# Will this change to a Trainium2 kernel pass its check?

The kernel runs 3 model parts in a row (beit, qwen317, starcoder3) on the 8 cores of one Trainium2 chip. It is written with Tile and Bass and kept as a source tree under src/, which a build step joins into one file. The check builds it, runs it in the instruction-level simulator with the race detector on, and compares the outputs with a reference. The source before the change passes.

## The change

~~~diff
--- a/src/common/exchange.py
+++ b/src/common/exchange.py
@@ -15,13 +15,14 @@
         assert engines.bit_count() == ENGINES[rank], (arm, rank)
         for out, src in sends:
             k.nc.gpsimd.remote_dma(out(rank), src, k.sem[landed], k.sem["first_sent"], pid=first % CORES, routing_id=arm.pa.rid, dma_engine_mask=engines)
-def first_waits(k, engine, landed, count, sent=0):
+def first_waits(k, engine, landed, sent=0):
     for arm in engine.switch_core_id(n=128):
         rank = arm.logical % CORES
         if sent:
             engine.wait_ge(k.sem["first_sent"], sent * ENGINES[rank])
         if rank == 0:
-            engine.wait_ge(k.sem[landed], count * FIRST)
+            for name, count in landed.items():
+                engine.wait_ge(k.sem[name], count * FIRST)
         elif not sent:
             engine.nop()
 
--- a/src/main.py
+++ b/src/main.py
@@ -31,6 +31,11 @@
 LOCAL = [*stream.names(), *counts.SEMS, *consts.SEMS, *b_load.SEMS, *b_fold.SEMS, *b_ln1.SEMS, *b_attn.SEMS, *b_oproj.SEMS, *b_mlp.SEMS, *b_tail.SEMS,
          *q_load.SEMS, *q_qkv.SEMS, *q_attn.SEMS, *q_oproj.SEMS, *mlp.SEMS, *s_norm.SEMS, *s_mlp.SEMS]
 REMOTE = [*b_attn.REMOTE, *b_oproj.REMOTE, *b_mlp.REMOTE, *b_tail.REMOTE, *q_oproj.REMOTE, *mlp.REMOTE, *s_norm.REMOTE, *s_mlp.REMOTE]
+def store(k, n):
+    for a in range(2):
+        out = k.outs[n][a * 128 : (a + 1) * 128, :].rearrange("(r q) (j c) -> j q r c", q=16, j=8)
+        for j in range(8):
+            k.nc.sync.dma_start(out=out[j], in_=k.sb(f"y{n}_sb")[16 * j : 16 * j + 16, a, :, :])
 def tile_stack_beit_qwen317_starcoder3_kernel(tc, ins, outs):
     nc = tc.nc
     base = -(-nc.sbuf_base // 32) * 32
@@ -42,8 +47,6 @@
             plan.place(part)
         k = Kit(tc, ins, outs, plan)
         k.y0_all = nc.dram_tensor("y0_all", [640, 1024], BF)
-        k.y1_all = nc.dram_tensor("y1_all", [256, 2048], BF)
-        k.y2_all = nc.dram_tensor("y2_all", [256, 3072], BF)
         k.sem = sems.take(tc, LOCAL, REMOTE)
         used = [n for n in plan.tensors if n not in (*second.FIRST_USED, *third.FIRST_USED)]
         end1, end2, end3 = (k.sem[f"end{n}"] for n in (1, 2, 3))
@@ -54,20 +57,21 @@
             first.act(k)
             first.dve(k)
             first.pool(k)
-        with tc.tile_critical(name="hidden", done={(end2, 1): k.memory(second.USED), (end2, 2): [k.y0_all[:, :], k.y1_all[:, :]]}):
+        with tc.tile_critical(name="hidden", done={(end2, 1): k.memory(n for n in second.USED if n != "y1_sb"), (end2, 2): [k.y0_all[:, :], k.sb("y1_sb")[:]]}):
             second.sp(k)
             second.pe(k)
             second.act(k)
             second.dve(k)
             second.pool(k)
-        nc.sync.dma_start(out=outs[1][:, :], in_=k.y1_all[:, :])
         with tc.If(rank == 0):
-            nc.sync.dma_start(out=outs[0][:, :], in_=k.y0_all[:, :])
-        with tc.tile_critical(name="last", done={(end3, 1): [*k.memory(third.USED), k.y2_all[:, :]]}):
+            nc.sync.dma_start(out=outs[0][:, :], in_=k.y0_all[:, :], max_dma_last_dim=1024)
+            store(k, 1)
+        with tc.tile_critical(name="last", done={(end3, 1): k.memory(third.USED)}):
             third.sp(k)
             third.pe(k)
             third.act(k)
             third.dve(k)
             third.pool(k)
-        nc.sync.dma_start(out=outs[2][:, :], in_=k.y2_all[:, :])
+        with tc.If(rank == 0):
+            store(k, 2)
 
--- a/src/qwen/plan.py
+++ b/src/qwen/plan.py
@@ -17,7 +17,7 @@
     wide, _ = stack(ACTS, ("q_h_all", (128, 2, 8, 256), BF), ("q_h2_all", (128, 2, 8, 256), BF))
     turned = stack(ACTS + 8_192, ("q_hT0", (128, 16, 128), BF))[0] + stack(ACTS + 30_720, ("q_hT1", (128, 16, 128), BF))[0]
     part, _ = stack(ACTS + 30_720, ("q_part", (128, 2, 2048), BF))
-    acts, end = stack(ACTS + 40_960, ("q_x1T", (128, 2, 256), F32), ("q_h2T", (128, 2, 256), BF), ("q_y1T", (128, 2, 256), BF), ("q_y1", (128, 2, 256), BF),
+    acts, end = stack(ACTS + 40_960, ("q_x1T", (128, 2, 256), F32), ("q_h2T", (128, 2, 256), BF), ("q_y1T", (128, 2, 384), BF), ("q_y1", (128, 2, 256), BF),
                       *mlp.ROWS, ("r_sq", (128, 2, 256), F32), ("r_g", (128, 2, 384), F32), ("r_tok", (128, 2, 64), F32), ("r_rs", (128, 2, 16), F32),
                       ("s_mom", (128, 2, 48), F32), ("s_h", (128, 2, 384), BF))
     assert end <= ACTS + 58_880, end - ACTS
--- a/src/sections/second.py
+++ b/src/sections/second.py
@@ -7,7 +7,7 @@
 from src.star import mlp as s_mlp
 from src.star import norm as s_norm
 Q, S = q_mlp.M, s_mlp.M
-FIRST_USED = ("q_recv", "q_y1T", "q_y1", "m_hid", "m_silu", "s_mom", "s_t", "s_h", "s_h_all", "s_wup", "s_wdown", "s_bd", "s_res", "s_part", "s_recv")
+FIRST_USED = ("q_recv", "q_y1T", "q_y1", "m_hid", "m_silu", "s_mom", "s_t", "s_h", "s_h_all", "s_wup", "s_wdown", "s_bd", "s_res", "s_part", "s_recv", "s_xa", "s_xb", "s_xr", "y1_sb")
 USED = (*FIRST_USED, "b_y0", "ident", "pick", "ones32", "twos32", "eps5", "eps6", "warm", "vecs2", "q_h2_all", "q_wgu", "q_wdown", "q_part", "q_x1T",
         "r_sq", "r_g", "r_tok", "r_rs")
 def pe(k):
@@ -59,11 +59,13 @@
     q_mlp.up_dve(k, 4)
     s_norm.moments_dve(k, 0)
     s_norm.norm_dve(k, 0)
+    s_norm.order_dve(k, 0)
     q_mlp.up_dve(k, 5)
     mlp.down_dve(k, Q, 1)
     s_norm.out_dve(k, 1)
     s_norm.moments_dve(k, 1)
     s_norm.norm_dve(k, 1)
+    s_norm.order_dve(k, 1)
     mlp.down_dve(k, S, 0)
 def pool(k):
     b_tail.rows_pool(k)
@@ -82,8 +84,6 @@
     for name, count in (("m_ed", 7), ("m_ea", 7), ("f_p", 6)):
         sp.wait_ge(k.sem[name], count)
     sp.nop().then_inc(k.sem["end2"], 1)
-    exchange.first_waits(k, sp, "y0_in", 5)
-    for name, count in (("y1_in", 64),):
-        sp.wait_ge(k.sem[name], count)
+    exchange.first_waits(k, sp, {"y0_in": 5, "y1_in": 2})
     sp.nop().then_inc(k.sem["end2"], 1)
 
--- a/src/sections/third.py
+++ b/src/sections/third.py
@@ -1,9 +1,9 @@
 from src.common import exchange, mlp
 from src.star import mlp as s_mlp
 S = s_mlp.M
-FIRST_USED = ("s_y2",)
-USED = ("spread", "vecs2", "m_hid", "s_h_all", "s_wup", "s_wdown", "s_part", "s_recv", "s_res", "s_y2")
-SENDS = {"a_sent": 5, "h_sent": 4, "d_sent": 5, "y_sent": 4, "p_sent": 6, "sent": 14}
+FIRST_USED = ("s_y2", "y2_sb")
+USED = ("spread", "vecs2", "m_hid", "s_h_all", "s_wup", "s_wdown", "s_part", "s_recv", "s_res", *FIRST_USED)
+SENDS = {"a_sent": 5, "h_sent": 4, "d_sent": 5, "y_sent": 4, "p_sent": 6, "sent": 4}
 def pe(k):
     s_mlp.up_pe(k, 3)
     s_mlp.up_pe(k, 4)
@@ -25,10 +25,8 @@
     s_mlp.rows_pool(k, 1)
 def sp(k):
     sp = k.nc.sync
-    for a in range(2):
-        sp.wait_ge(k.sem[f"y2_in{a}"], 48)
     for name, n in SENDS.items():
         sp.wait_ge(k.sem[name], n * exchange.SENT)
-    exchange.first_waits(k, sp, "y0_in", 5, sent=5)
+    exchange.first_waits(k, sp, {"y2_in": 2}, sent=9)
     sp.nop().then_inc(k.sem["end3"], 1)
 
--- a/src/star/load.py
+++ b/src/star/load.py
@@ -3,7 +3,7 @@
 from src.qwen.load import END as QWEN_END
 WUP = QWEN_END
 BDOWN = WUP + CHUNKS
-WDOWN = BDOWN + 3
+WDOWN = BDOWN + 1
 END = WDOWN + 2 * CHUNKS
 def loads(k):
     out = []
@@ -11,9 +11,8 @@
     for c in range(CHUNKS):
         at = slice(c * CHUNK, (c + 1) * CHUNK)
         out.append((k.sb("s_wup")[:, :, at], up[:, :, at], free))
-    bias = k.ins["starcoder3_b_down"][:].rearrange("(n j c) -> n j c", n=3, j=8)
-    for n in range(3):
-        out.append((k.sb("s_bd")[:, n, :], bias[n].unsqueeze(1).to_broadcast([8, 16, 128]), None))
+    bias = k.ins["starcoder3_b_down"][:].rearrange("(j c) -> j c", j=8)
+    out.append((k.sb("s_bd")[:], bias.unsqueeze(1).to_broadcast([8, 16, 384]), None))
     down = rows(k, "starcoder3_w_down")
     windows = (("m_u", 4), ("p_in0", 16)), (("m_u", 6), ("h3_in0", 16)), (("p_in1", 16),)
     for m in range(2 * CHUNKS):
--- a/src/star/mlp.py
+++ b/src/star/mlp.py
@@ -5,8 +5,8 @@
 from src.star import load
 from src.star.config import FT
 SEMS = ("z_b", "z_p", "z_y")
-REMOTE = ("y2_in0", "y2_in1")
-PLACES = 3
+REMOTE = ("y2_in",)
+BLOCK = 384
 class M:
     down, down_load, part, recv = "s_wdown", load.WDOWN, "s_part", "s_recv"
     unit, half, first, chunks, sent = 6, 2, 8, 6, 64
@@ -32,31 +32,23 @@
     op.then_inc(s["m_h"], 1)
 def bias_pool(k, a):
     nc, s = k.nc.gpsimd, k.sem
-    for n in range(PLACES):
-        stream.landed(k, nc, load.BDOWN + n)
-    nc.wait_ge(s["f_rows"], a + 1)
-    for n in range(PLACES):
-        y1 = k.sb("q_y1")[:, a, n % 2 * 128 : n % 2 * 128 + 128]
-        nc.tensor_tensor(k.sb("s_res")[:, a, n, :], y1, k.sb("s_bd")[:, n, :], ADD).then_inc(s["z_b"], 1)
+    stream.landed(k, nc, load.BDOWN)
+    nc.wait_ge(s["f_rows"], 2 * a + 2)
+    nc.tensor_tensor(k.sb("s_res")[:, a, :], k.sb("s_xr")[:, a, :], k.sb("s_bd")[:], ADD).then_inc(s["z_b"], 1)
 def sum_pe(k, a):
     nc, s, recv = k.nc.tensor, k.sem, k.sb("s_recv")[:, a, :]
     nc.wait_ge(s[f"p_in{2 + a}"], exchange.LANDED)
     nc.wait_ge(*((s["z_y"], 1) if a else (s["f_d"], 12)))
-    for n in range(PLACES):
-        for j in range(8):
-            sel = k.sb("spread")[:, 112 - 16 * j : 240 - 16 * j]
-            at = (8 * n + j) * 128
-            mm = nc.matmul(k.bank(3)[:, n * 128 : (n + 1) * 128], sel, recv[:, at : at + 128], start=j == 0, stop=j == 7)
+    for j in range(8):
+        sel = k.sb("spread")[:, 112 - 16 * j : 240 - 16 * j]
+        mm = nc.matmul(k.bank(3)[:, 0:BLOCK], sel, recv[:, j * BLOCK : (j + 1) * BLOCK], start=j == 0, stop=j == 7)
     mm.then_inc(s["z_p"], 1)
 def rows_dve(k, a):
     nc, s = k.nc.vector, k.sem
-    nc.wait_ge(s["z_b"], PLACES * (a + 1))
+    nc.wait_ge(s["z_b"], a + 1)
     nc.wait_ge(s["z_p"], a + 1)
-    ps = k.bank(3)[:, 0 : PLACES * 128].rearrange("p (n c) -> p n c", n=PLACES)
-    nc.tensor_tensor(k.sb("s_y2")[:, a, :, :], ps, k.sb("s_res")[:, a, :, :], ADD).then_inc(s["z_y"], 1)
+    nc.tensor_tensor(k.sb("s_y2")[:, a, :], k.bank(3)[:, 0:BLOCK], k.sb("s_res")[:, a, :], ADD).then_inc(s["z_y"], 1)
 def rows_pool(k, a):
     k.nc.gpsimd.wait_ge(k.sem["z_y"], a + 1)
-    for n in range(PLACES):
-        out = k.y2_all[a * 128 : (a + 1) * 128, n * 1024 : (n + 1) * 1024]
-        exchange.spread(k, out, k.sb("s_y2")[:, a, n, :], "R (j q) c -> S (R q) (j c)", f"y2_in{a}", "sent", q=16)
+    exchange.to_first(k, [(lambda rank: k.sb("y2_sb")[:, a, rank, :], k.sb("s_y2")[:, a, :])], "y2_in")
 
--- a/src/star/norm.py
+++ b/src/star/norm.py
@@ -3,15 +3,16 @@
 from src.common.counts import ROOT_STAR, STAT_STAR
 from src.common.kit import ACT, ADD, FREE, MUL, SUB
 from src.star.config import D, FT, WRAP
-SEMS = ("f_p", "f_d", "f_sq", "f_rows")
+SEMS = ("f_p", "f_d", "f_sq", "f_x", "f_rows")
 REMOTE = ("h3_in0", "h3_in1", "y1_in")
+ROWS, RES = 256, 384
 def sum_pe(k, a):
     nc, s = k.nc.tensor, k.sem
     nc.wait_ge(s[f"p_in{a}"], exchange.LANDED)
     nc.wait_ge(*((s["f_d"], 4) if a else (s["root"], ROOT_STAR)))
     rows.add_up(k, k.bank(3), k.sb("q_recv")[:, a, :], WRAP).then_inc(s["f_p"], 1)
 def out_dve(k, a):
-    nc, s, y1 = k.nc.vector, k.sem, k.sb("q_y1T")[:, a, :]
+    nc, s, y1 = k.nc.vector, k.sem, k.sb("q_y1T")[:, a, 0:256]
     nc.wait_ge(s["f_p"], 3 * a + 1)
     nc.tensor_tensor(y1, k.bank(3)[:, 0:256], k.sb("q_x1T")[:, a, :], ADD).then_inc(s["f_d"], 1)
     nc.wait_ge(s["f_d"], 8 * a + 1)
@@ -23,15 +24,21 @@
 def out_act(k, a):
     nc, s = k.nc.scalar, k.sem
     nc.wait_ge(s["f_d"], 8 * a + 1)
-    nc.activation(k.sb("r_sq")[:, a, :], k.sb("q_y1T")[:, a, :], ACT.Square).then_inc(s["f_sq"], 1)
+    nc.activation(k.sb("r_sq")[:, a, :], k.sb("q_y1T")[:, a, 0:256], ACT.Square).then_inc(s["f_sq"], 1)
+def order_dve(k, a):
+    nc, s, y1 = k.nc.vector, k.sem, k.sb("q_y1T")[:, a, :]
+    nc.tensor_copy(y1[:, 256:384], y1[:, 0:128]).then_inc(s["f_x"], 1)
+    if a:
+        nc.wait_ge(s["f_rows"], 2)
+    nc.tensor_copy(k.sb("s_xa")[:].rearrange("p (t j q) -> p t j q", t=2, q=16), y1[:, 0:256].rearrange("p (j t q) -> p t j q", t=2, q=16))
+    nc.wait_ge(s["f_x"], 2 * a + 1)
+    nc.tensor_copy(k.sb("s_xb")[:].rearrange("p (t j q) -> p t j q", t=3, q=16), y1.rearrange("p (j t q) -> p t j q", t=3, q=16)).then_inc(s["f_x"], 1)
 def rows_pe(k, a):
-    nc, s = k.nc.tensor, k.sem
-    nc.wait_ge(s["f_d"], 8 * a + 1)
-    if a:
-        nc.wait_ge(s["f_rows"], a)
-    for n in range(2):
-        at = slice(n * 128, (n + 1) * 128)
-        t = nc.transpose(k.bank_bf(2)[:, at], k.sb("q_y1T")[:, a, at], k.sb("ident")[:])
+    nc, s, ps = k.nc.tensor, k.sem, k.bank_bf(2)
+    nc.wait_ge(s["f_x"], 2 * a + 2)
+    for n in range(5):
+        src = k.sb("s_xa")[:, n * 128 : (n + 1) * 128] if n < 2 else k.sb("s_xb")[:, (n - 2) * 128 : (n - 1) * 128]
+        t = nc.transpose(ps[:, n * 128 : (n + 1) * 128], src, k.sb("ident")[:])
     t.then_inc(s["f_p"], 1)
 def total_pe(k, a):
     nc, s, tok = k.nc.tensor, k.sem, k.sb("r_tok")[:, a, :]
@@ -41,12 +48,11 @@
 def rows_act(k, a):
     nc, s = k.nc.scalar, k.sem
     nc.wait_ge(s["f_p"], 3 * a + 3)
-    nc.activation(k.sb("q_y1")[:, a, :], k.bank_bf(2)[:, 0:256], ACT.Copy).then_inc(s["f_rows"], 1)
+    nc.activation(k.sb("q_y1")[:, a, :], k.bank_bf(2)[:, 0:ROWS], ACT.Copy).then_inc(s["f_rows"], 1)
+    nc.activation(k.sb("s_xr")[:, a, :], k.bank_bf(2)[:, ROWS : ROWS + RES], ACT.Copy).then_inc(s["f_rows"], 1)
 def rows_pool(k, a):
-    k.nc.gpsimd.wait_ge(k.sem["f_rows"], a + 1)
-    for n in range(2):
-        out = k.y1_all[a * 128 : (a + 1) * 128, n * 1024 : (n + 1) * 1024]
-        exchange.spread(k, out, k.sb("q_y1")[:, a, n * 128 : (n + 1) * 128], "R (j q) c -> S (R q) (j c)", "y1_in", "sent", q=16)
+    k.nc.gpsimd.wait_ge(k.sem["f_rows"], 2 * a + 1)
+    exchange.to_first(k, [(lambda rank: k.sb("y1_sb")[:, a, rank, :], k.sb("q_y1")[:, a, :])], "y1_in")
 def moments_dve(k, a):
     nc, s, ps = k.nc.vector, k.sem, k.bank(3)
     mean, sq, var = (k.sb("s_mom")[:, a, n * 16 : (n + 1) * 16] for n in range(3))
@@ -61,7 +67,7 @@
     nc.wait_ge(s["f_d"], 8 * a + 4)
     nc.activation(k.sb("r_rs")[:, a, :], k.sb("s_mom")[:, a, 32:48], ACT.Sqrt, bias=k.sb("eps5")[:]).then_inc(s["root"], 1)
 def norm_dve(k, a):
-    nc, s, rs, y1 = k.nc.vector, k.sem, k.sb("r_rs")[:, a, :], k.sb("q_y1T")[:, a, :]
+    nc, s, rs, y1 = k.nc.vector, k.sem, k.sb("r_rs")[:, a, :], k.sb("q_y1T")[:, a, 0:256]
     t, g, h = k.sb("s_t")[:, a, :], k.sb("r_g")[:, a, :], k.sb("s_h")[:, a, :]
     nc.tensor_tensor(rows.tiles(t), rows.tiles(y1), rows.each_tile(k.sb("s_mom")[:, a, 0:16], WRAP), SUB).then_inc(s["f_d"], 1)
     nc.wait_ge(s["root"], ROOT_STAR + a + 1)
--- a/src/star/plan.py
+++ b/src/star/plan.py
@@ -2,12 +2,15 @@
 from src.common.kit import BF, F32
 from src.common.layout import ACTS, W1, W2
 def plan():
-    up, end = stack(W1, ("s_wup", (128, 24, 768), BF), ("s_bd", (128, 3, 128), BF), ("s_res", (128, 2, 3, 128), F32))
+    up, end = stack(W1, ("s_wup", (128, 24, 768), BF), ("s_bd", (128, 384), BF), ("s_res", (128, 2, 384), F32),
+                    ("s_xa", (128, 256), BF), ("s_xb", (128, 384), BF), ("s_xr", (128, 2, 384), BF))
     assert end <= W2
-    recv, end = stack(W2 + 8_192, ("s_recv", (128, 2, 3072), BF), ("s_y2", (128, 2, 3, 128), BF), ("s_t", (128, 2, 256), F32))
+    recv, end = stack(W2 + 8_192, ("s_recv", (128, 2, 3072), BF), ("s_y2", (128, 2, 384), BF), ("s_t", (128, 2, 256), F32))
     assert end <= W2 + 24_576
     down, _ = stack(W2 + 24_576, ("s_wdown", (128, 6, 3072), BF))
+    outs, end = stack(W2 + 73_728, ("y1_sb", (128, 2, 8, 256), BF), ("y2_sb", (128, 2, 8, 384), BF))
+    assert end <= ACTS
     wide, end = stack(ACTS + 16_384, ("s_h_all", (128, 2, 8, 384), BF), ("s_part", (128, 2, 3072), BF))
     assert end == ACTS + 40_960
-    return up + recv + down + wide
+    return up + recv + down + outs + wide
 
~~~

## Review

The change moves y1 and y2 from DRAM spreads to SBUF tiles on the first core and adds reordering copies. How do the remote sends in src/common/exchange.py count their arrivals, and what do LANDED, FIRST, SENT and ENGINES hold?

~~~text
$ cat -n src/common/exchange.py | sed -n '1,26p'
1	from concourse.replica_groups import get_dma_mask_from_physical, logical_to_physical_core_id
2	from src.common.kit import CORES
3	LANDED, SENT = 16, 16
4	ENGINES = (16, 16, 16, 16, 8, 8, 8, 8)
5	FIRST = sum(ENGINES)
6	def spread(k, out, src, pattern, landed, sent, **sizes):
7	    k.nc.gpsimd.remote_dma_broadcast_einops(out, src, k.sem[landed], k.sem[sent], repeat=pattern, sizes=sizes or None)
8	def scatter(k, out, src, pattern, landed, sent, **sizes):
9	    k.nc.gpsimd.remote_dma_broadcast_einops(out, src, k.sem[landed], k.sem[sent], rearrange=pattern, sizes=sizes or None)
10	def to_first(k, sends, landed):
11	    for arm in k.nc.gpsimd.switch_core_id(n=128):
12	        rank = arm.logical % CORES
13	        first = logical_to_physical_core_id(arm.logical - rank, arm.node_id_4)
14	        engines = get_dma_mask_from_physical(arm.pa.phys, first)
15	        assert engines.bit_count() == ENGINES[rank], (arm, rank)
16	        for out, src in sends:
17	            k.nc.gpsimd.remote_dma(out(rank), src, k.sem[landed], k.sem["first_sent"], pid=first % CORES, routing_id=arm.pa.rid, dma_engine_mask=engines)
18	def first_waits(k, engine, landed, count, sent=0):
19	    for arm in engine.switch_core_id(n=128):
20	        rank = arm.logical % CORES
21	        if sent:
22	            engine.wait_ge(k.sem["first_sent"], sent * ENGINES[rank])
23	        if rank == 0:
24	            engine.wait_ge(k.sem[landed], count * FIRST)
25	        elif not sent:
26	            engine.nop()
~~~

For each send made by all ranks the first core awaits FIRST, the sum of ENGINES, and each sender counts ENGINES of its rank on first_sent. What are the present waits and writes of q_y1T, f_d, f_rows and f_p in src/star/norm.py?

~~~text
$ cat -n src/star/norm.py | sed -n '1,80p'
1	from src.common import exchange, rows
2	from src.common.consts import column
3	from src.common.counts import ROOT_STAR, STAT_STAR
4	from src.common.kit import ACT, ADD, FREE, MUL, SUB
5	from src.star.config import D, FT, WRAP
6	SEMS = ("f_p", "f_d", "f_sq", "f_rows")
7	REMOTE = ("h3_in0", "h3_in1", "y1_in")
8	def sum_pe(k, a):
9	    nc, s = k.nc.tensor, k.sem
10	    nc.wait_ge(s[f"p_in{a}"], exchange.LANDED)
11	    nc.wait_ge(*((s["f_d"], 4) if a else (s["root"], ROOT_STAR)))
12	    rows.add_up(k, k.bank(3), k.sb("q_recv")[:, a, :], WRAP).then_inc(s["f_p"], 1)
13	def out_dve(k, a):
14	    nc, s, y1 = k.nc.vector, k.sem, k.sb("q_y1T")[:, a, :]
15	    nc.wait_ge(s["f_p"], 3 * a + 1)
16	    nc.tensor_tensor(y1, k.bank(3)[:, 0:256], k.sb("q_x1T")[:, a, :], ADD).then_inc(s["f_d"], 1)
17	    nc.wait_ge(s["f_d"], 8 * a + 1)
18	    tok = k.sb("r_tok")[:, a, :].rearrange("p (h s q) -> p s h q", h=2, q=16)
19	    halves = y1.rearrange("p (h n q) -> p h q n", h=2, q=16)
20	    nc.tensor_reduce(tok[:, 0, :, :], halves, axis=FREE, op=ADD)
21	    nc.wait_ge(s["f_sq"], a + 1)
22	    nc.tensor_reduce(tok[:, 1, :, :], k.sb("r_sq")[:, a, :].rearrange("p (h n q) -> p h q n", h=2, q=16), axis=FREE, op=ADD).then_inc(s["stat"], 1)
23	def out_act(k, a):
24	    nc, s = k.nc.scalar, k.sem
25	    nc.wait_ge(s["f_d"], 8 * a + 1)
26	    nc.activation(k.sb("r_sq")[:, a, :], k.sb("q_y1T")[:, a, :], ACT.Square).then_inc(s["f_sq"], 1)
27	def rows_pe(k, a):
28	    nc, s = k.nc.tensor, k.sem
29	    nc.wait_ge(s["f_d"], 8 * a + 1)
30	    if a:
31	        nc.wait_ge(s["f_rows"], a)
32	    for n in range(2):
33	        at = slice(n * 128, (n + 1) * 128)
34	        t = nc.transpose(k.bank_bf(2)[:, at], k.sb("q_y1T")[:, a, at], k.sb("ident")[:])
35	    t.then_inc(s["f_p"], 1)
36	def total_pe(k, a):
37	    nc, s, tok = k.nc.tensor, k.sem, k.sb("r_tok")[:, a, :]
38	    nc.wait_ge(s["stat"], STAT_STAR + a + 1)
39	    nc.matmul(k.bank(3)[:, 256:288], k.sb("twos32")[:].to_broadcast([128, 128]), tok[:, 0:32], start=True, stop=False)
40	    nc.matmul(k.bank(3)[:, 256:288], k.sb("ones32")[:].to_broadcast([128, 128]), tok[:, 32:64], start=False, stop=True).then_inc(s["f_p"], 1)
41	def rows_act(k, a):
42	    nc, s = k.nc.scalar, k.sem
43	    nc.wait_ge(s["f_p"], 3 * a + 3)
44	    nc.activation(k.sb("q_y1")[:, a, :], k.bank_bf(2)[:, 0:256], ACT.Copy).then_inc(s["f_rows"], 1)
45	def rows_pool(k, a):
46	    k.nc.gpsimd.wait_ge(k.sem["f_rows"], a + 1)
47	    for n in range(2):
48	        out = k.y1_all[a * 128 : (a + 1) * 128, n * 1024 : (n + 1) * 1024]
49	        exchange.spread(k, out, k.sb("q_y1")[:, a, n * 128 : (n + 1) * 128], "R (j q) c -> S (R q) (j c)", "y1_in", "sent", q=16)
50	def moments_dve(k, a):
51	    nc, s, ps = k.nc.vector, k.sem, k.bank(3)
52	    mean, sq, var = (k.sb("s_mom")[:, a, n * 16 : (n + 1) * 16] for n in range(3))
53	    nc.wait_ge(s["f_p"], 3 * a + 2)
54	    nc.tensor_scalar(mean, ps[:, 256:272], 1.0 / D, 0.0, MUL, ADD).then_inc(s["f_d"], 1)
55	    nc.wait_ge(s["f_d"], 8 * a + 2)
56	    nc.tensor_tensor(sq, mean, mean, MUL).then_inc(s["f_d"], 1)
57	    nc.wait_ge(s["f_d"], 8 * a + 3)
58	    nc.scalar_tensor_tensor(var, ps[:, 272:288], 1.0 / D, sq, MUL, SUB).then_inc(s["f_d"], 1)
59	def root_act(k, a):
60	    nc, s = k.nc.scalar, k.sem
61	    nc.wait_ge(s["f_d"], 8 * a + 4)
62	    nc.activation(k.sb("r_rs")[:, a, :], k.sb("s_mom")[:, a, 32:48], ACT.Sqrt, bias=k.sb("eps5")[:]).then_inc(s["root"], 1)
63	def norm_dve(k, a):
64	    nc, s, rs, y1 = k.nc.vector, k.sem, k.sb("r_rs")[:, a, :], k.sb("q_y1T")[:, a, :]
65	    t, g, h = k.sb("s_t")[:, a, :], k.sb("r_g")[:, a, :], k.sb("s_h")[:, a, :]
66	    nc.tensor_tensor(rows.tiles(t), rows.tiles(y1), rows.each_tile(k.sb("s_mom")[:, a, 0:16], WRAP), SUB).then_inc(s["f_d"], 1)
67	    nc.wait_ge(s["root"], ROOT_STAR + a + 1)
68	    nc.reciprocal(rs, rs).then_inc(s["flip"], 1)
69	    nc.wait_ge(s["flip"], ROOT_STAR + a + 1)
70	    nc.wait_ge(s["f_d"], 8 * a + 5)
71	    nc.tensor_tensor(rows.tiles(t), rows.tiles(t), rows.each_tile(rs, WRAP), MUL).then_inc(s["f_d"], 1)
72	    nc.wait_ge(s["f_d"], 8 * a + 6)
73	    for lo, hi in ((0, WRAP), (WRAP, FT)):
74	        gain = rows.each_token(column(k, "starcoder3_g_m", lo, hi - lo), hi - lo)
75	        op = nc.tensor_tensor(rows.tiles(g[:, lo * 16 : hi * 16]), rows.tiles(t[:, 0 : (hi - lo) * 16]), gain, MUL)
76	    op.then_inc(s["f_d"], 1)
77	    nc.wait_ge(s["f_d"], 8 * a + 7)
78	    nc.tensor_tensor(rows.tiles(h), rows.tiles(g), rows.each_token(column(k, "starcoder3_b_m", 0, FT), FT), ADD).then_inc(s["f_d"], 1)
79	def norm_pool(k, a):
80	    k.nc.gpsimd.wait_ge(k.sem["f_d"], 8 * a + 8)
~~~

Besides src/star/norm.py the order of calls per engine decides the new waits. In what order does src/sections/second.py run pe, act, dve and pool?

~~~text
$ cat -n src/sections/second.py | sed -n '1,80p'
1	from src.beit import tail as b_tail
2	from src.beit.load import END as BEIT_END
3	from src.common import exchange, mlp, stream
4	from src.qwen import load as q_load
5	from src.qwen import mlp as q_mlp
6	from src.star import load as s_load
7	from src.star import mlp as s_mlp
8	from src.star import norm as s_norm
9	Q, S = q_mlp.M, s_mlp.M
10	FIRST_USED = ("q_recv", "q_y1T", "q_y1", "m_hid", "m_silu", "s_mom", "s_t", "s_h", "s_h_all", "s_wup", "s_wdown", "s_bd", "s_res", "s_part", "s_recv")
11	USED = (*FIRST_USED, "b_y0", "ident", "pick", "ones32", "twos32", "eps5", "eps6", "warm", "vecs2", "q_h2_all", "q_wgu", "q_wdown", "q_part", "q_x1T",
12	        "r_sq", "r_g", "r_tok", "r_rs")
13	def pe(k):
14	    for u in (0, 1, 2):
15	        q_mlp.up_pe(k, u)
16	    mlp.down_pe(k, Q, 0)
17	    q_mlp.up_pe(k, 3)
18	    s_norm.sum_pe(k, 0)
19	    q_mlp.up_pe(k, 4)
20	    s_norm.total_pe(k, 0)
21	    q_mlp.up_pe(k, 5)
22	    mlp.down_pe(k, Q, 1)
23	    s_norm.rows_pe(k, 0)
24	    s_mlp.up_pe(k, 0)
25	    s_mlp.up_pe(k, 1)
26	    s_norm.sum_pe(k, 1)
27	    s_mlp.up_pe(k, 2)
28	    s_norm.total_pe(k, 1)
29	    mlp.down_pe(k, S, 0)
30	    s_norm.rows_pe(k, 1)
31	def act(k):
32	    k.warm("Silu", 3)
33	    for u in (0, 1, 2):
34	        q_mlp.up_act(k, u)
35	    mlp.down_act(k, Q, 0)
36	    q_mlp.up_act(k, 3)
37	    s_norm.out_act(k, 0)
38	    q_mlp.up_act(k, 4)
39	    s_norm.root_act(k, 0)
40	    k.warm("Silu", 6)
41	    q_mlp.up_act(k, 5)
42	    mlp.down_act(k, Q, 1)
43	    s_norm.rows_act(k, 0)
44	    k.warm("Gelu_apprx_tanh", 4)
45	    for u in (0, 1):
46	        s_mlp.up_act(k, u)
47	    s_norm.out_act(k, 1)
48	    s_mlp.up_act(k, 2)
49	    s_norm.root_act(k, 1)
50	    k.warm("Gelu_apprx_tanh", 5)
51	    mlp.down_act(k, S, 0)
52	    s_norm.rows_act(k, 1)
53	def dve(k):
54	    for u in (0, 1, 2):
55	        q_mlp.up_dve(k, u)
56	    mlp.down_dve(k, Q, 0)
57	    q_mlp.up_dve(k, 3)
58	    s_norm.out_dve(k, 0)
59	    q_mlp.up_dve(k, 4)
60	    s_norm.moments_dve(k, 0)
61	    s_norm.norm_dve(k, 0)
62	    q_mlp.up_dve(k, 5)
63	    mlp.down_dve(k, Q, 1)
64	    s_norm.out_dve(k, 1)
65	    s_norm.moments_dve(k, 1)
66	    s_norm.norm_dve(k, 1)
67	    mlp.down_dve(k, S, 0)
68	def pool(k):
69	    b_tail.rows_pool(k)
70	    mlp.down_pool(k, Q, 0)
71	    s_norm.norm_pool(k, 0)
72	    mlp.down_pool(k, Q, 1)
73	    s_norm.rows_pool(k, 0)
74	    s_mlp.bias_pool(k, 0)
75	    s_norm.norm_pool(k, 1)
76	    mlp.down_pool(k, S, 0)
77	    s_norm.rows_pool(k, 1)
78	    s_mlp.bias_pool(k, 1)
79	def sp(k):
80	    sp = k.nc.sync
~~~

The new tiles s_xa, s_xb, s_xr, y1_sb and y2_sb are placed in src/star/plan.py. The widened q_y1T and the new tiles share the slab with other plans. What does src/qwen/plan.py place, and at which offsets?

~~~text
$ cat -n src/qwen/plan.py | sed -n '1,24p'
1	from src.common import mlp
2	from src.common.arena import stack
3	from src.common.kit import BF, F32
4	from src.common.layout import ACTS, TAIL, W1, W2
5	def plan():
6	    weights, end = stack(W2, ("q_wqkv", (128, 16, 512), BF), ("q_wo", (128, 2, 2048), BF), ("q_wgu", (128, 3, 2, 16, 256), BF), ("q_wdown", (128, 6, 2048), BF))
7	    assert end == ACTS
8	    early, end = stack(TAIL, ("q_ss", (16, 2), F32), ("q_ss_all", (128, 2), F32), ("q_cs", (128, 2, 2, 64), BF), ("q_gn", (128, 2, 128), BF))
9	    attn, end = stack(W1, ("q_tab", (128, 2, 4, 3, 64), F32), ("q_un", (128, 2, 512), F32), ("q_rope", (128, 2, 4, 3, 64), F32), ("q_junk", (128, 3, 128), BF),
10	                      ("q_qk", (128, 2, 3, 128), BF), ("q_qkT", (128, 2, 3, 128), BF), ("q_v", (128, 2, 128), BF), ("q_p", (128, 2, 2, 256), BF),
11	                      ("q_pT", (128, 2, 4, 128), BF), ("q_mixT", (128, 2, 2, 128), BF), ("q_small", (128, 64), F32))
12	    assert end <= W1 + 27_136, end - W1
13	    handed, _ = stack(W1 + 27_136, ("b_hg", (128, 2, 256), BF))
14	    recv, end = stack(W1 + 35_328, ("q_recv_o", (128, 2, 2048), BF))
15	    assert end == W2
16	    recv2, _ = stack(W2, ("q_recv", (128, 2, 2048), BF))
17	    wide, _ = stack(ACTS, ("q_h_all", (128, 2, 8, 256), BF), ("q_h2_all", (128, 2, 8, 256), BF))
18	    turned = stack(ACTS + 8_192, ("q_hT0", (128, 16, 128), BF))[0] + stack(ACTS + 30_720, ("q_hT1", (128, 16, 128), BF))[0]
19	    part, _ = stack(ACTS + 30_720, ("q_part", (128, 2, 2048), BF))
20	    acts, end = stack(ACTS + 40_960, ("q_x1T", (128, 2, 256), F32), ("q_h2T", (128, 2, 256), BF), ("q_y1T", (128, 2, 256), BF), ("q_y1", (128, 2, 256), BF),
21	                      *mlp.ROWS, ("r_sq", (128, 2, 256), F32), ("r_g", (128, 2, 384), F32), ("r_tok", (128, 2, 64), F32), ("r_rs", (128, 2, 16), F32),
22	                      ("s_mom", (128, 2, 48), F32), ("s_h", (128, 2, 384), BF))
23	    assert end <= ACTS + 58_880, end - ACTS
24	    return weights + early + attn + handed + recv + recv2 + wide + turned + part + acts
~~~

Offsets in the Qwen plan are relative to W1, W2, ACTS and TAIL. Which values does src/common/layout.py give them?

~~~text
$ cat -n src/common/layout.py | sed -n '1,5p'
1	CONSTS = 0
2	W1 = 3_328
3	W2 = W1 + 43_520
4	ACTS = W2 + 98_304
5	TAIL = ACTS + 66_176
~~~

The Qwen and StarCoder tiles are placed by arena.stack. How does src/common/arena.py stack tiles, round their offsets and bound the slab?

~~~text
$ cat -n src/common/arena.py | sed -n '1,24p'
1	from concourse import mybir
2	from src.common.kit import F32
3	SIZE = 212_832
4	def nbytes(shape, dtype):
5	    n = mybir.dt.size(dtype)
6	    for d in shape[1:]:
7	        n *= d
8	    return n
9	class Arena:
10	    def __init__(self, nc, slab, base, psum):
11	        self.nc, self.slab, self.base, self.psum, self.tensors = nc, slab, base, psum, {}
12	    def place(self, plan):
13	        for name, shape, dtype, offset in plan:
14	            assert offset % 32 == 0 and offset + nbytes(shape, dtype) <= SIZE, (name, offset, nbytes(shape, dtype))
15	            assert name not in self.tensors, name
16	            self.tensors[name] = self.nc.alloc_sbuf_tensor_at(name, list(shape), dtype, offset=self.base + offset)
17	def stack(offset, *rows):
18	    plan = []
19	    for name, shape, dtype in rows:
20	        plan.append((name, shape, dtype, offset))
21	        offset += -(-nbytes(shape, dtype) // 32) * 32
22	    return plan, offset
23	def psum_tensor(nc):
24	    return nc.alloc_psum_tensor("psum_all", [128, 8 * 512], F32)
~~~

By the plans, q_wdown starts at W2 plus 16384 plus 8192 plus 49152, that is 73728, where y1_sb also starts. What do the down functions in src/common/mlp.py read and await?

~~~text
$ cat -n src/common/mlp.py | sed -n '1,44p'
1	from src.common import exchange, stream
2	from src.common.kit import ACT, BF
3	CHUNKS, CHUNK = 3, 256
4	SEMS = ("m_u", "m_s", "m_h", "m_d", "m_ed", "m_ea", "p_sent")
5	REMOTE = ("p_in0", "p_in1", "p_in2", "p_in3")
6	ROWS = [("m_hid", (128, 2, 6, 128), BF), ("m_silu", (128, 2, CHUNK), BF)]
7	def free(k, engine, M, u):
8	    if u % CHUNKS == 0 and M.first:
9	        engine.wait_ge(k.sem["m_d"], M.before * (u // CHUNKS + 1))
10	def down_pe(k, M, a):
11	    nc, s = k.nc.tensor, k.sem
12	    nc.wait_ge(s["m_h"], M.unit + CHUNKS * (a + 1))
13	    for c in range(M.chunks):
14	        n = M.first + M.chunks * a + c
15	        if c >= 4:
16	            nc.wait_ge(s["m_ea" if c % 2 else "m_ed"], (n - 4) // 2 + 1)
17	        elif c == 0 and n:
18	            nc.wait_ge(s["m_ed"], n // 2)
19	            nc.wait_ge(s["m_ea"], n // 2)
20	        for m in range(6):
21	            if a == 0 and c == 0:
22	                stream.landed(k, nc, M.down_load + m)
23	            mm = nc.matmul(k.bank(4 + c % 4), k.sb("m_hid")[:, a, m, :], k.sb(M.down)[:, m, c * 512 : (c + 1) * 512], start=m == 0, stop=m == 5)
24	        mm.then_inc(s["m_d"], 1)
25	def down_dve(k, M, a):
26	    empty(k, k.nc.vector, M, a, 0)
27	def down_act(k, M, a):
28	    empty(k, k.nc.scalar, M, a, 1)
29	def empty(k, engine, M, a, odd):
30	    s = k.sem
31	    if M.sent:
32	        engine.wait_ge(s["p_sent"], M.sent)
33	    for c in range(odd, M.chunks, 2):
34	        engine.wait_ge(s["m_d"], M.first + M.chunks * a + c + 1)
35	        out, ps = k.sb(M.part)[:, a, c * 512 : (c + 1) * 512], k.bank(4 + c % 4)
36	        if odd:
37	            engine.activation(out, ps, ACT.Copy).then_inc(s["m_ea"], 1)
38	        else:
39	            engine.tensor_copy(out, ps).then_inc(s["m_ed"], 1)
40	def down_pool(k, M, a):
41	    nc, s, n = k.nc.gpsimd, k.sem, M.first + M.chunks * (a + 1)
42	    nc.wait_ge(s["m_ed"], n // 2)
43	    nc.wait_ge(s["m_ea"], n // 2)
44	    exchange.scatter(k, k.sb(M.recv)[:, a, :], k.sb(M.part)[:, a, :], "R (S q) c -> S (R q) c", f"p_in{M.half + a}", "p_sent")
~~~

What do the engines of src/sections/third.py run, and in which order, after the second section?

~~~text
$ cat -n src/sections/third.py | sed -n '1,33p'
1	from src.common import exchange, mlp
2	from src.star import mlp as s_mlp
3	S = s_mlp.M
4	FIRST_USED = ("s_y2",)
5	USED = ("spread", "vecs2", "m_hid", "s_h_all", "s_wup", "s_wdown", "s_part", "s_recv", "s_res", "s_y2")
6	SENDS = {"a_sent": 5, "h_sent": 4, "d_sent": 5, "y_sent": 4, "p_sent": 6, "sent": 14}
7	def pe(k):
8	    s_mlp.up_pe(k, 3)
9	    s_mlp.up_pe(k, 4)
10	    s_mlp.sum_pe(k, 0)
11	    s_mlp.up_pe(k, 5)
12	    mlp.down_pe(k, S, 1)
13	    s_mlp.sum_pe(k, 1)
14	def act(k):
15	    for u in (3, 4, 5):
16	        s_mlp.up_act(k, u)
17	    mlp.down_act(k, S, 1)
18	def dve(k):
19	    s_mlp.rows_dve(k, 0)
20	    mlp.down_dve(k, S, 1)
21	    s_mlp.rows_dve(k, 1)
22	def pool(k):
23	    s_mlp.rows_pool(k, 0)
24	    mlp.down_pool(k, S, 1)
25	    s_mlp.rows_pool(k, 1)
26	def sp(k):
27	    sp = k.nc.sync
28	    for a in range(2):
29	        sp.wait_ge(k.sem[f"y2_in{a}"], 48)
30	    for name, n in SENDS.items():
31	        sp.wait_ge(k.sem[name], n * exchange.SENT)
32	    exchange.first_waits(k, sp, "y0_in", 5, sent=5)
33	    sp.nop().then_inc(k.sem["end3"], 1)
~~~

Open hazards: y1_sb over q_wdown while the first core's down_pe(Q, 1) reads it, tiles after q_y1T shifted by 512, bank 2, f_rows and f_x counts, output stores. The first core's reads of the q_wdown bytes that y1_sb covers must be ordered before a remote write to y1_sb. Which lines in src name p_in, h2_in, h3_in, q_wdown, q_recv_o or bank 2?

~~~text
$ grep -rnE 'p_in|h2_in|h3_in|"q_wdown"|q_recv_o|b_wdown|bank(_bf)?\(2|y1_in' src
src/qwen/mlp.py:7:    down, down_load, part, recv = "q_wdown", load.WDOWN, "q_part", "q_recv"
src/qwen/mlp.py:15:        nc.wait_ge(s[f"h2_in{a}"], exchange.LANDED)
src/qwen/attn.py:12:        t = nc.transpose(k.bank_bf(2)[:, h * 128 : (h + 1) * 128], k.sb("q_qk")[:, a, h, :], k.sb("ident")[:])
src/qwen/attn.py:50:    nc.tensor_copy(k.sb("q_qkT")[:, a, :, :], k.bank_bf(2)[:, 0:384].rearrange("p (h t) -> p h t", h=3)).then_inc(s["q_td"], 1)
src/qwen/plan.py:6:    weights, end = stack(W2, ("q_wqkv", (128, 16, 512), BF), ("q_wo", (128, 2, 2048), BF), ("q_wgu", (128, 3, 2, 16, 256), BF), ("q_wdown", (128, 6, 2048), BF))
src/qwen/plan.py:14:    recv, end = stack(W1 + 35_328, ("q_recv_o", (128, 2, 2048), BF))
src/qwen/load.py:20:    out += [(k.sb("q_wdown")[:, m, :], down[:, m, :], handed) for m in range(6)]
src/qwen/oproj.py:8:REMOTE = ("o_in0", "o_in1", "h2_in0", "h2_in1")
src/qwen/oproj.py:37:    exchange.scatter(k, k.sb("q_recv_o")[:, a, :], k.sb("q_part")[:, a, :], "R (S q) c -> S (R q) c", f"o_in{a}", "p_sent")
src/qwen/oproj.py:45:    rows.add_up(k, k.bank(3), k.sb("q_recv_o")[:, a, :], FT).then_inc(s["x_p"], 1)
src/qwen/oproj.py:74:    exchange.spread(k, k.sb("q_h2_all")[:, a, :, :], k.sb("q_h2T")[:, a, :], "R p c -> S p R c", f"h2_in{a}", "sent")
src/sections/first.py:139:    for name, count in (("x_p", 4), ("t_a", 9), ("root", counts.ROOT_QMLP + 2), ("x_d", 6), ("h2_in0", 16)):
src/sections/second.py:11:USED = (*FIRST_USED, "b_y0", "ident", "pick", "ones32", "twos32", "eps5", "eps6", "warm", "vecs2", "q_h2_all", "q_wgu", "q_wdown", "q_part", "q_x1T",
src/sections/second.py:86:    for name, count in (("y1_in", 64),):
src/common/mlp.py:5:REMOTE = ("p_in0", "p_in1", "p_in2", "p_in3")
src/common/mlp.py:44:    exchange.scatter(k, k.sb(M.recv)[:, a, :], k.sb(M.part)[:, a, :], "R (S q) c -> S (R q) c", f"p_in{M.half + a}", "p_sent")
src/beit/mlp.py:24:                    mm = nc.matmul(k.bank(2 * m + n)[:, 0 : (a1 - a0) * 128], k.sb("b_wup")[:, j, m * 128 : (m + 1) * 128], rhs, start=j == 0, stop=j == FT - 1)
src/beit/mlp.py:32:            nc.activation(k.sb("b_hidT")[:, m, a0 * 128 : a1 * 128], k.bank(2 * m + n)[:, 0 : (a1 - a0) * 128], ACT.Gelu_apprx_tanh,
src/beit/mlp.py:45:            mm = nc.matmul(k.bank(PAIR[a] + n), k.sb("b_hidT")[:, m, a * 128 : (a + 1) * 128], k.sb("b_wdown")[:, m, n * 512 : (n + 1) * 512], start=m == 0, stop=m == MT - 1)
src/beit/attn.py:43:    return k.bank(2 * (u % DEPTH), 2)
src/beit/plan.py:6:                       ("b_wup", (128, 8, 512), BF), ("b_wdown", (128, 4, 1024), BF))
src/beit/fold.py:38:    nc.matmul(k.bank(2)[:, 0:128], k.sb("b_one")[0:1, :], k.sb("b_vrow")[0:1, :], start=True, stop=True).then_inc(s["w_b"], 1)
src/beit/fold.py:56:    nc.tensor_tensor(k.sb("b_bvb")[:], k.bank(2)[:, 0:128], k.sb("b_bv")[:], ADD).then_inc(s["w_d"], 1)
src/beit/load.py:27:    out.append((k.sb("b_wdown")[:], rows(k, "beit_w_down"), (("l_qe", 3 * TILES), ("l_ve", TILES))))
src/star/norm.py:7:REMOTE = ("h3_in0", "h3_in1", "y1_in")
src/star/norm.py:10:    nc.wait_ge(s[f"p_in{a}"], exchange.LANDED)
src/star/norm.py:34:        t = nc.transpose(k.bank_bf(2)[:, at], k.sb("q_y1T")[:, a, at], k.sb("ident")[:])
src/star/norm.py:44:    nc.activation(k.sb("q_y1")[:, a, :], k.bank_bf(2)[:, 0:256], ACT.Copy).then_inc(s["f_rows"], 1)
src/star/norm.py:49:        exchange.spread(k, out, k.sb("q_y1")[:, a, n * 128 : (n + 1) * 128], "R (j q) c -> S (R q) (j c)", "y1_in", "sent", q=16)
src/star/norm.py:81:    exchange.spread(k, k.sb("s_h_all")[:, a, :, :], k.sb("s_h")[:, a, :], "R p c -> S p R c", f"h3_in{a}", "sent")
src/star/mlp.py:19:        nc.wait_ge(s[f"h3_in{a}"], exchange.LANDED)
src/star/mlp.py:43:    nc.wait_ge(s[f"p_in{2 + a}"], exchange.LANDED)
src/star/load.py:10:    up, free = rows(k, "starcoder3_w_up"), (("x_p", 3), ("y_sent", 64), ("h2_in1", 16))
src/star/load.py:18:    windows = (("m_u", 4), ("p_in0", 16)), (("m_u", 6), ("h3_in0", 16)), (("p_in1", 16),)
~~~

In src/common/mlp.py down_pe waits for m_h, and src/qwen/mlp.py:15 waits for h2_in. What do the exchange at the end of src/qwen/oproj.py and its waits order before h2_in1?

~~~text
$ cat -n src/qwen/oproj.py | sed -n '28,74p'
28	    if a == 0:
29	        k.nc.scalar.wait_ge(k.sem["h_sent"], 4 * exchange.SENT)
30	    for c in (1, 3):
31	        k.nc.scalar.wait_ge(k.sem["x_o"], 4 * a + c + 1)
32	        k.nc.scalar.activation(k.sb("q_part")[:, a, c * 512 : (c + 1) * 512], k.bank(4 + c), ACT.Copy).then_inc(k.sem["x_ea"], 1)
33	def empty_pool(k, a):
34	    nc, s = k.nc.gpsimd, k.sem
35	    nc.wait_ge(s["x_ed"], 2 * a + 2)
36	    nc.wait_ge(s["x_ea"], 2 * a + 2)
37	    exchange.scatter(k, k.sb("q_recv_o")[:, a, :], k.sb("q_part")[:, a, :], "R (S q) c -> S (R q) c", f"o_in{a}", "p_sent")
38	def sum_pe(k, a):
39	    nc, s = k.nc.tensor, k.sem
40	    nc.wait_ge(s[f"o_in{a}"], exchange.LANDED)
41	    if a == 0:
42	        nc.wait_ge(s["q_ex"], 4)
43	    else:
44	        nc.wait_ge(s["root"], ROOT_QMLP + 1)
45	    rows.add_up(k, k.bank(3), k.sb("q_recv_o")[:, a, :], FT).then_inc(s["x_p"], 1)
46	def square_pe(k, a):
47	    nc, s = k.nc.tensor, k.sem
48	    nc.wait_ge(s["stat"], STAT_QMLP + a + 1)
49	    nc.matmul(k.bank(3)[:, 256:272], k.sb("ones32")[:].to_broadcast([128, 128]), k.sb("r_tok")[:, a, 0:16], start=True, stop=True).then_inc(s["x_p"], 1)
50	def rows_dve(k, a):
51	    nc, s, x1 = k.nc.vector, k.sem, k.sb("q_x1T")[:, a, :]
52	    nc.wait_ge(s["x_p"], 2 * a + 1)
53	    y0 = k.sb("b_y0T")[:, a, :].unsqueeze(1).to_broadcast([128, 2, 128])
54	    nc.tensor_tensor(x1.rearrange("p (n c) -> p n c", n=2), k.bank(3)[:, 0:256].rearrange("p (n c) -> p n c", n=2), y0, ADD).then_inc(s["x_d"], 1)
55	    nc.wait_ge(s["x_d"], 3 * a + 1)
56	    gain = rows.each_token(column(k, "qwen317_g_m", 0, FT), FT)
57	    nc.tensor_tensor(rows.tiles(k.sb("r_g")[:, a, 0:256]), rows.tiles(x1), gain, MUL).then_inc(s["x_d"], 1)
58	    nc.wait_ge(s["x_sq"], a + 1)
59	    nc.tensor_reduce(k.sb("r_tok")[:, a, 0:16], rows.by_token(k.sb("r_sq")[:, a, :]), axis=FREE, op=ADD).then_inc(s["stat"], 1)
60	def rows_act(k, a):
61	    nc, s = k.nc.scalar, k.sem
62	    nc.wait_ge(s["x_d"], 3 * a + 1)
63	    nc.activation(k.sb("r_sq")[:, a, :], k.sb("q_x1T")[:, a, :], ACT.Square).then_inc(s["x_sq"], 1)
64	    nc.wait_ge(s["x_p"], 2 * a + 2)
65	    nc.activation(k.sb("r_rs")[:, a, :], k.bank(3)[:, 256:272], ACT.Sqrt, bias=k.sb("eps6")[:], scale=1.0 / D).then_inc(s["root"], 1)
66	def norm_dve(k, a):
67	    nc, s, rs = k.nc.vector, k.sem, k.sb("r_rs")[:, a, :]
68	    nc.wait_ge(s["root"], ROOT_QMLP + a + 1)
69	    nc.reciprocal(rs, rs).then_inc(s["flip"], 1)
70	    nc.wait_ge(s["flip"], ROOT_QMLP + a + 1)
71	    nc.tensor_tensor(rows.tiles(k.sb("q_h2T")[:, a, :]), rows.tiles(k.sb("r_g")[:, a, 0:256]), rows.each_tile(rs, FT), MUL).then_inc(s["x_d"], 1)
72	def norm_pool(k, a):
73	    k.nc.gpsimd.wait_ge(k.sem["x_d"], 3 * a + 3)
74	    exchange.spread(k, k.sb("q_h2_all")[:, a, :, :], k.sb("q_h2T")[:, a, :], "R p c -> S p R c", f"h2_in{a}", "sent")
~~~

In src/qwen/oproj.py norm_pool sends h2_in of each half after x_d reaches 3a+3. No wait that was read orders the first core's down_pe(Q, 1) before the remote writes of half 0 of y1_sb. What does the check report?

## Verdict

1. The change sends y1 rows into y1_sb on rank 0 instead of DRAM y1_all. y1_sb starts at W2+73728. In src/qwen/plan.py q_wdown starts at 16384+8192+49152=73728, so half 0 of y1_sb (2*2048=4096 bytes) covers q_wdown[:, 0, :].
2. Rank 0 reads that slice in down_pe(Q, 1), src/common/mlp.py:23. Previously y1_all shared nothing with it.
3. Another rank sends half 0 from rows_pool(0) after f_rows, from rows_act(0), after f_p 3 and its own down_pe(Q, 1). Data from rank 0 reach it by p_in0, which proves rank 0's down_pe(Q, 0). p_in1 proves the second, but sum_pe(1) waits for it only after rows_pe(0) (second.py:23-26). h3_in0 is awaited by PE after rows_pe(0) too, and precedes down_pool(Q, 1) in the pool order. The race should fire.
4. Half 1 of y1_sb follows p_in1; y2_sb follows p_in2: closed.
5. f_x 2 and 4, f_rows 2 before the second s_xa, s_xb and bank 2 writes: closed by the order of pe, act, dve.
6. s_xa, s_xb, s_xr end at W1+43520=W2; q_recv_o was read by PE earlier. Shifted rows end at 58368, below 58880: closed as far as read.
7. Sends: sent 2+2=4, first_sent 5+2+2=9. Stores on rank 0 alone remain open, likely harmless like outs[0]. Item 3 weighs most.

Forecast: data race.

## The check

~~~text
tile_stack_beit_qwen317_starcoder3.py: 36 modules, 1658 lines
E   concourse.bass_interp.WorkerRaceCondition: Worker process crashed during simulation: 1 (exit code 1)
E   Worker 1 raised bass_rust.RaceCondition: Multi-core race on timed_kernel/y1_sb_211: prior op issued by core 0, current op issued by core 3 (detected on core 0)
E   WRITE(timed_kernel/y1_sb_211) without proper synchronization with prior op READ(timed_kernel/q_wdown_165) which is core 0 PE instruction #1135, but this WRITE is only synchronized with core 0 PE instructions through #918.
E   Prior Instruction I-2638 :  PE Matmult out=[dt.float32@psum_all_set+2560:[[4096, 128], [1, 512]]] in=[dt.bfloat16@timed_kernel/q_wdown_165_set+512:[[12288, 128], [1, 512]], dt.bfloat16@timed_kernel/m_hid_193_set+768:[[1536, 128], [1, 128]]] start_tensor_calc=True stop_tensor_calc=False tile_size=(128, 128) tile_position=(0, 0)  layer=timed_kernel
E   Current Instruction I-3828 :  PL RemoteDMAHostgenTriggerAnt out=[dt.bfloat16@timed_kernel/y1_sb_211_set+768:[[4096, 128], [1, 256]]] in=[dt.bfloat16@timed_kernel/q_y1_192_set:[[512, 128], [1, 256]]] local_sem_update=SyncUpdate(sync_type='semaphore', id=111, ant_name='first_sent', update_mode='sem-add-imm', update_value=16, update_reg=None) dma_engine_masks=[65535] alu_ops=[0] n_srcs=[1] n_dsts=[1] dst_core_ids=[4] dst_routing_ids=[0] dst_write_sems=[225] dst_write_sem_names=['y1_in'] src_core_ids=[256] src_read_sems=[256] src_read_sem_names=['']  layer=timed_kernel
E   Prior READ AP: PhysicalAccessPattern(ap=[[12288, 128], [1, 512]], offset=512, dtype=dt.bfloat16, dynamic_ap_info=None, memref='timed_kernel/q_wdown_165', memsetref='timed_kernel/q_wdown_165_set', shape_register=None, bass_ap=None)
E   Current WRITE AP: PhysicalAccessPattern(ap=[[4096, 128], [1, 256]], offset=768, dtype=dt.bfloat16, dynamic_ap_info=None, memref='timed_kernel/y1_sb_211', memsetref='timed_kernel/y1_sb_211_set', shape_register=None, bass_ap=None)
E   Shadow view of prior READ:1617
E   Shadow view of current WRITE:1770
E   Prior Instruction Traceback:
E     File "test_sim_stack_beit_qwen317_starcoder3.py", line 1161, in test_tile_stack_beit_qwen317_starcoder3
E       _rtest()
E     File "test_sim_stack_beit_qwen317_starcoder3.py", line 867, in test_tile_stack_beit_qwen317_starcoder3
E       _ret = tile_stack_beit_qwen317_starcoder3_kernel(tc, ins, outs)
E     File "src/main.py:62, in tile_stack_beit_qwen317_starcoder3_kernel
E       sections_second__pe(k)
E     File "src/sections/second.py:22, in sections_second__pe
E       common_mlp__down_pe(k, sections_second__Q, 1)
E     File "src/common/mlp.py:23, in common_mlp__down_pe
E       mm = nc.matmul(k.bank(4 + c % 4), k.sb("m_hid")[:, a, m, :], k.sb(M.down)[:, m, c * 512 : (c + 1) * 512], start=m == 0, stop=m == 5)
E   Current Instruction Traceback:
E     File "test_sim_stack_beit_qwen317_starcoder3.py", line 1161, in test_tile_stack_beit_qwen317_starcoder3
E       _rtest()
E     File "test_sim_stack_beit_qwen317_starcoder3.py", line 867, in test_tile_stack_beit_qwen317_starcoder3
E       _ret = tile_stack_beit_qwen317_starcoder3_kernel(tc, ins, outs)
E     File "src/main.py:65, in tile_stack_beit_qwen317_starcoder3_kernel
E       sections_second__pool(k)
E     File "src/sections/second.py:75, in sections_second__pool
E       star_norm__rows_pool(k, 0)
E     File "src/star/norm.py:55, in star_norm__rows_pool
E       common_exchange__to_first(k, [(lambda rank: k.sb("y1_sb")[:, a, rank, :], k.sb("q_y1")[:, a, :])], "y1_in")
E     File "src/common/exchange.py:17, in common_exchange__to_first
E       k.nc.gpsimd.remote_dma(out(rank), src, k.sem[landed], k.sem["first_sent"], pid=first % common_kit__CORES, routing_id=arm.pa.rid, dma_engine_mask=engines)
1 failed
~~~

## Finding the cause

The check reports remote writes of y1_sb against the first core's down_pe(Q, 1) reads of q_wdown. ACTS to ACTS+8192 holds q_h_all by src/qwen/plan.py line 17. Which lines name q_h_all, b_x, b_hT or b_h2T_all?

~~~text
$ grep -rnE '"(q_h_all|b_x|b_hT|b_h2T_all)"' src
src/qwen/plan.py:17:    wide, _ = stack(ACTS, ("q_h_all", (128, 2, 8, 256), BF), ("q_h2_all", (128, 2, 8, 256), BF))
src/qwen/qkv.py:18:        src = k.sb("q_h_all")[:, a, :, 64 * g : 64 * g + 64].rearrange("p r (j q) -> p r j q", q=16)
src/beit/tail.py:54:    exchange.spread(k, k.sb("q_h_all")[:, a, :, :], k.sb("b_hg")[:, a, :], "R p t -> S p R t", f"y_in{a}", "y_sent")
src/beit/mlp.py:12:    nc, s, h2T = k.nc.tensor, k.sem, k.sb("b_h2T_all")
src/beit/plan.py:11:    first, _ = stack(ACTS, ("b_x", (128, 5, 1024), BF), ("b_hT", (128, 8, 640), BF))
src/beit/plan.py:16:    mlp, _ = stack(ACTS, ("b_h2T_all", (128, 8, 8, 80), BF), ("b_recv", (128, 5, 1024), BF), ("b_part", (128, 5, 1024), BF),
src/beit/load.py:10:    tiles = [(k.sb("b_x")[:, i, :], x[i * 128 : (i + 1) * 128, :], None) for i in range(TILES)]
src/beit/ln1.py:9:    x, bn, mv = k.sb("b_x"), k.sb("b_bn"), k.sb("b_mv")
src/beit/ln1.py:40:    nc.tensor_scalar(k.sb("b_h")[:, n, :], k.sb("b_x")[:, n, :], k.sb("b_mv")[:, n, 0:1], rs, SUB, MUL).then_inc(s["l_hn"], 1)
src/beit/ln1.py:46:    nc, s, hT = k.nc.scalar, k.sem, k.sb("b_hT")
src/beit/ln1.py:68:    nc, s, h, hT, w = k.nc.tensor, k.sem, k.sb("b_h"), k.sb("b_hT"), k.sb("b_wf")
src/beit/oproj.py:97:        exchange.spread(k, k.sb("b_h2T_all")[:, :, at, :], k.sb("b_h2T")[:, at, :], "R p j t -> S p R j t", f"h_in{p}", "h_sent")
~~~

Which engines read the rows of q_h_all in src/qwen/qkv.py, and what waits follow those reads?

~~~text
$ cat -n src/qwen/qkv.py | sed -n '1,75p'
1	from src.common import exchange, stream
2	from src.common.counts import ROOT_QIN, ROOT_QK
3	from src.common.kit import ACT, ADD, MUL, SUB
4	from src.qwen import load
5	from src.qwen.config import DH, FT
6	SEMS = ("q_gd", "q_ga", "q_qkv", "q_un", "q_v", "q_sq", "q_rot")
7	RS, SSU, FR, FS = 0, 2, 8, 16
8	def order_dve(k, a):
9	    order(k, k.nc.vector, a, 0)
10	def order_act(k, a):
11	    order(k, k.nc.scalar, a, 1)
12	def order(k, engine, a, odd):
13	    engine.wait_ge(k.sem[f"y_in{a}"], exchange.LANDED)
14	    if a:
15	        engine.wait_ge(k.sem["d_o"], 10)
16	    for g in (odd, odd + 2):
17	        out = k.sb(f"q_hT{a}")[:, 4 * g : 4 * g + 4, :].rearrange("p j (r q) -> p r j q", q=16)
18	        src = k.sb("q_h_all")[:, a, :, 64 * g : 64 * g + 64].rearrange("p r (j q) -> p r j q", q=16)
19	        if odd:
20	            engine.activation(out, src, ACT.Copy).then_inc(k.sem["q_ga"], 1)
21	        else:
22	            engine.tensor_copy(out, src).then_inc(k.sem["q_gd"], 1)
23	def pe(k, a, j0, j1):
24	    nc, s = k.nc.tensor, k.sem
25	    for j in range(j0, j1):
26	        if a == 0 and j == 0:
27	            for n in range(3):
28	                stream.landed(k, nc, load.WQKV + n)
29	        if j % 4 == 0:
30	            nc.wait_ge(s["q_ga" if j % 8 else "q_gd"], 2 * a + j // 8 + 1)
31	        mm = nc.matmul(k.bank(a), k.sb(f"q_hT{a}")[:, j, :], k.sb("q_wqkv")[:, j, :], start=j == 0, stop=j == FT - 1)
32	    if j1 == FT:
33	        mm.then_inc(s["q_qkv"], 1)
34	def root_act(k, a):
35	    nc, s, small = k.nc.scalar, k.sem, k.sb("q_small")
36	    nc.wait_ge(s[f"ss_in{a}"], exchange.LANDED)
37	    nc.activation(small[:, RS + a : RS + a + 1], k.sb("q_ss_all")[:, a : a + 1], ACT.Sqrt, bias=k.sb("eps6")[:], scale=1.0 / 1024).then_inc(s["root"], 1)
38	def root_dve(k, a):
39	    nc, s, rs = k.nc.vector, k.sem, k.sb("q_small")[:, RS + a : RS + a + 1]
40	    nc.wait_ge(s["root"], ROOT_QIN + a + 1)
41	    nc.reciprocal(rs, rs).then_inc(s["flip"], 1)
42	def empty_act(k, a):
43	    nc, s, small = k.nc.scalar, k.sem, k.sb("q_small")
44	    nc.wait_ge(s["flip"], ROOT_QIN + a + 1)
45	    nc.wait_ge(s["q_qkv"], a + 1)
46	    nc.activation(k.sb("q_un")[:, a, :], k.bank(a), ACT.Copy, scale=small[:, RS + a : RS + a + 1]).then_inc(s["q_un"], 1)
47	    nc.wait_ge(s["q_un"], a + 1)
48	    for h in range(3):
49	        nc.activation(k.sb("q_junk")[:, h, :], k.sb("q_un")[:, a, h * DH : (h + 1) * DH], ACT.Square,
50	                      accum_out=small[:, SSU + 3 * a + h : SSU + 3 * a + h + 1]).then_inc(s["q_sq"], 1)
51	    nc.wait_ge(s["q_sq"], 3 * a + 3)
52	    nc.activation(small[:, FR + 4 * a : FR + 4 * a + 3], small[:, SSU + 3 * a : SSU + 3 * a + 3], ACT.Sqrt, bias=k.sb("eps6")[:], scale=1.0 / DH).then_inc(s["root"], 1)
53	    k.warm("Exp", a)
54	def value_pool(k, a):
55	    nc, s = k.nc.gpsimd, k.sem
56	    nc.wait_ge(s["q_un"], a + 1)
57	    nc.tensor_copy(k.sb("q_v")[:, a, :], k.sb("q_un")[:, a, 3 * DH : 4 * DH]).then_inc(s["q_v"], 1)
58	def rotate_dve(k, a):
59	    nc, s, small = k.nc.vector, k.sem, k.sb("q_small")
60	    rope, tab, qk = k.sb("q_rope")[:, a, :, :, :], k.sb("q_tab"), k.sb("q_qk")
61	    nc.wait_ge(s["q_un"], a + 1)
62	    if a == 0:
63	        nc.wait_ge(s["q_tab"], 8)
64	    u = k.sb("q_un")[:, a, 0 : 3 * DH].rearrange("p (h two c) -> p two h c", two=2, c=DH // 2)
65	    for t, half in enumerate((0, 1, 1, 0)):
66	        nc.tensor_tensor(rope[:, t, :, :], u[:, half, :, :], tab[:, a, t, :, :], MUL).then_inc(s["q_rot"], 1)
67	    for n, op in enumerate((SUB, ADD)):
68	        nc.wait_ge(s["q_rot"], 7 * a + 2 * n + 2)
69	        nc.tensor_tensor(qk[:, a, :, n * 64 : n * 64 + 64], rope[:, 2 * n, :, :], rope[:, 2 * n + 1, :, :], op).then_inc(s["q_rot"], 1)
70	    fr = small[:, FR + 4 * a : FR + 4 * a + 3]
71	    nc.wait_ge(s["root"], ROOT_QK + a + 1)
72	    nc.reciprocal(fr, fr).then_inc(s["flip"], 1)
73	    nc.wait_ge(s["flip"], ROOT_QK + a + 1)
74	    nc.wait_ge(s["q_rot"], 7 * a + 6)
75	    nc.tensor_scalar(qk[:, a, 2, :], qk[:, a, 2, :], fr[:, 2:3], 0.0, MUL, ADD).then_inc(s["q_rot"], 1)
~~~

The plans read so far place tiles with stack. Which lines in all of src place tiles at ACTS, so that the first 8192 bytes there can be checked against live tiles?

~~~text
$ grep -rnE 'stack\(|ACTS' src
src/qwen/plan.py:4:from src.common.layout import ACTS, TAIL, W1, W2
src/qwen/plan.py:6:    weights, end = stack(W2, ("q_wqkv", (128, 16, 512), BF), ("q_wo", (128, 2, 2048), BF), ("q_wgu", (128, 3, 2, 16, 256), BF), ("q_wdown", (128, 6, 2048), BF))
src/qwen/plan.py:7:    assert end == ACTS
src/qwen/plan.py:8:    early, end = stack(TAIL, ("q_ss", (16, 2), F32), ("q_ss_all", (128, 2), F32), ("q_cs", (128, 2, 2, 64), BF), ("q_gn", (128, 2, 128), BF))
src/qwen/plan.py:9:    attn, end = stack(W1, ("q_tab", (128, 2, 4, 3, 64), F32), ("q_un", (128, 2, 512), F32), ("q_rope", (128, 2, 4, 3, 64), F32), ("q_junk", (128, 3, 128), BF),
src/qwen/plan.py:13:    handed, _ = stack(W1 + 27_136, ("b_hg", (128, 2, 256), BF))
src/qwen/plan.py:14:    recv, end = stack(W1 + 35_328, ("q_recv_o", (128, 2, 2048), BF))
src/qwen/plan.py:16:    recv2, _ = stack(W2, ("q_recv", (128, 2, 2048), BF))
src/qwen/plan.py:17:    wide, _ = stack(ACTS, ("q_h_all", (128, 2, 8, 256), BF), ("q_h2_all", (128, 2, 8, 256), BF))
src/qwen/plan.py:18:    turned = stack(ACTS + 8_192, ("q_hT0", (128, 16, 128), BF))[0] + stack(ACTS + 30_720, ("q_hT1", (128, 16, 128), BF))[0]
src/qwen/plan.py:19:    part, _ = stack(ACTS + 30_720, ("q_part", (128, 2, 2048), BF))
src/qwen/plan.py:20:    acts, end = stack(ACTS + 40_960, ("q_x1T", (128, 2, 256), F32), ("q_h2T", (128, 2, 256), BF), ("q_y1T", (128, 2, 384), BF), ("q_y1", (128, 2, 256), BF),
src/qwen/plan.py:23:    assert end <= ACTS + 58_880, end - ACTS
src/main.py:44:        rows, end = arena.stack(CONSTS, *consts.rows())
src/common/arena.py:17:def stack(offset, *rows):
src/common/layout.py:4:ACTS = W2 + 98_304
src/common/layout.py:5:TAIL = ACTS + 66_176
src/beit/plan.py:3:from src.common.layout import ACTS, TAIL, W1
src/beit/plan.py:5:    weights, _ = stack(W1, ("b_toep", (128, 2, 1152), BF), ("b_wqkv", (128, 3, 8, 128), BF), ("b_wo", (128, 8, 1024), BF),
src/beit/plan.py:7:    folded, _ = stack(W1 + 35_328, ("b_wf", (128, 3, 8, 128), BF), ("b_bvb", (128, 128), F32), ("b_vrow", (1, 128), F32), ("b_one", (1, 128), F32),
src/beit/plan.py:9:    weights2, _ = stack(ACTS + 40_960, ("b_p", (128, 3, 640), BF))
src/beit/plan.py:10:    packs, _ = stack(ACTS + 55_296, ("vec_rows0", (128, 128), BF), ("vec_rows1", (128, 128), BF), ("vec_rows2", (128, 128), BF))
src/beit/plan.py:11:    first, _ = stack(ACTS, ("b_x", (128, 5, 1024), BF), ("b_hT", (128, 8, 640), BF))
src/beit/plan.py:12:    attn, end = stack(ACTS + 20_480, ("b_qT", (128, 2, 640), BF), ("b_kT", (128, 640), BF), ("b_v", (128, 5, 128), BF),
src/beit/plan.py:14:    assert end <= ACTS + 30_720
src/beit/plan.py:15:    ring, _ = stack(ACTS + 30_720, ("b_h", (128, 5, 1024), BF))
src/beit/plan.py:16:    mlp, _ = stack(ACTS, ("b_h2T_all", (128, 8, 8, 80), BF), ("b_recv", (128, 5, 1024), BF), ("b_part", (128, 5, 1024), BF),
src/beit/plan.py:18:    keep, end = stack(ACTS + 40_960, ("b_x1", (80, 1024), F32), ("b_xb", (80, 1024), F32), ("b_bo", (80, 1024), BF),
src/beit/plan.py:24:    assert end <= TAIL, end - ACTS
src/star/plan.py:3:from src.common.layout import ACTS, W1, W2
src/star/plan.py:5:    up, end = stack(W1, ("s_wup", (128, 24, 768), BF), ("s_bd", (128, 384), BF), ("s_res", (128, 2, 384), F32),
src/star/plan.py:8:    recv, end = stack(W2 + 8_192, ("s_recv", (128, 2, 3072), BF), ("s_y2", (128, 2, 384), BF), ("s_t", (128, 2, 256), F32))
src/star/plan.py:10:    down, _ = stack(W2 + 24_576, ("s_wdown", (128, 6, 3072), BF))
src/star/plan.py:11:    outs, end = stack(W2 + 73_728, ("y1_sb", (128, 2, 8, 256), BF), ("y2_sb", (128, 2, 8, 384), BF))
src/star/plan.py:12:    assert end <= ACTS
src/star/plan.py:13:    wide, end = stack(ACTS + 16_384, ("s_h_all", (128, 2, 8, 384), BF), ("s_part", (128, 2, 3072), BF))
src/star/plan.py:14:    assert end == ACTS + 40_960
~~~

q_h_all is read by the ordering steps on ACT and DVE in src/qwen/qkv.py line 18, and PE waits for those copies. The plans show no tile of the second section in ACTS to ACTS+8192. Does y1_sb at ACTS clear the race?

The message names the remote write of y1_sb by core 3 against PE reads of q_wdown on core 0. src/star/plan.py line 11 of the change puts y1_sb at W2+73728, where q_wdown begins. Core 0 reads q_wdown in down_pe(Q, 1), src/common/mlp.py:23. Another core reaches rows_pool(0), src/star/norm.py:55, after p_in0, which covers only the first down unit of core 0; p_in1 is awaited later, in sum_pe(1). Nothing therefore orders the reads before the write. At ACTS the 8192 bytes of y1_sb fall on q_h_all, read at src/qwen/qkv.py:18. PE waits for those copies through q_ga and q_gd before it computes what p_in0 carries, so a write after p_in0 follows the reads.

~~~diff
--- a/src/star/plan.py
+++ b/src/star/plan.py
@@ -8,9 +8,11 @@
     recv, end = stack(W2 + 8_192, ("s_recv", (128, 2, 3072), BF), ("s_y2", (128, 2, 384), BF), ("s_t", (128, 2, 256), F32))
     assert end <= W2 + 24_576
     down, _ = stack(W2 + 24_576, ("s_wdown", (128, 6, 3072), BF))
-    outs, end = stack(W2 + 73_728, ("y1_sb", (128, 2, 8, 256), BF), ("y2_sb", (128, 2, 8, 384), BF))
+    early, end = stack(ACTS, ("y1_sb", (128, 2, 8, 256), BF))
+    assert end <= ACTS + 8_192
+    late, end = stack(W2 + 73_728, ("y2_sb", (128, 2, 8, 384), BF))
     assert end <= ACTS
     wide, end = stack(ACTS + 16_384, ("s_h_all", (128, 2, 8, 384), BF), ("s_part", (128, 2, 3072), BF))
     assert end == ACTS + 40_960
-    return up + recv + down + outs + wide
+    return up + recv + down + early + late + wide
 
~~~

The race on y1_sb and q_wdown likely disappears, because y1_sb then covers q_h_all, whose reads precede p_in0. y2_sb, moved to the start of q_wdown, is written after p_in2 and likely stays ordered. The check likely passes.

~~~text
tile_stack_beit_qwen317_starcoder3.py: 36 modules, 1660 lines
Relative error of output 0 in the simulator: 3.366e-03
Relative error of output 1 in the simulator: 4.791e-03
Relative error of output 2 in the simulator: 5.373e-03
1 passed
~~~

The fix was run again with one part left out at a time (lines of the changed kernel):
- src/star/plan.py:11: needed; without it: E   NameError: name 'early' is not defined
- src/star/plan.py:15: needed; without it: E   NameError: name 'outs' is not defined

## Why

In src/star/plan.py the change placed y1_sb at W2+73728, where q_wdown begins. Core 0 reads q_wdown in down_pe(Q, 1), and other cores write half 0 of y1_sb there from rows_pool(0). A sender's PE has by then waited for p_in0, which follows core 0's down_pe(Q, 0); its wait for p_in1, in sum_pe(1), comes after rows_pe(0). The RaceCondition bears this out: core 3's write was synchronized with core 0's PE through #918, the read was #1135. With y1_sb at ACTS, over q_h_all, whose reads at src/qwen/qkv.py:18 precede p_in0, the check passed; the same patch moved y2_sb, and no run separates the two moves.

In these runs a remote write into reused memory raced where core 0's reads lay beyond what the sender had awaited, and passed where they came before it.

Read before the verdict: src/common/exchange.py:1-26, src/star/norm.py:1-80, src/sections/second.py:1-80, src/qwen/plan.py:1-24, src/common/layout.py:1-5, src/common/arena.py:1-24, src/common/mlp.py:1-44, src/sections/third.py:1-33, src/qwen/oproj.py:28-74.
